# Will this change to a Trainium2 kernel pass its check?

The kernel runs 3 model parts in a row (eva02, sana, gemma270) on the 8 cores of one Trainium2 chip. It is written with Tile and Bass and kept as a source tree under src/, which a build step joins into one file. The check builds it, runs it in the instruction-level simulator with the race detector on, and compares the outputs with a reference. The source before the change passes.

## The change

~~~diff
--- a/src/common/turn.py
+++ b/src/common/turn.py
@@ -28,16 +28,22 @@
     mark = lane.mark(inst)
     m.bank_free(mark, bank)
     return mark
-def normalized(m, moments, x, x_at, z, out, pieces, scale, bias, again=()):
-    marks, done = {}, []
+def normal_blocks(m, moments, x, x_at, z, pieces):
+    ready, turned = [], []
     for ks, _, _ in pieces:
         a, b = ks[0] * 128, ks[-1] * 128 + 128
-        done.append(moments.rows(z[:, a:b], x[:, a:b], *(mark for at, mark in x_at if at < b)))
-    for (ks, bank, lane), ready in zip(pieces, done):
-        turned = blocks(m, bank, [z[:, k * 128 : (k + 1) * 128] for k in ks], [ready])
+        ready.append(moments.rows(z[:, a:b], x[:, a:b], *(mark for at, mark in x_at if at < b)))
+    for (ks, bank, _), mark in zip(pieces, ready):
+        turned.append(blocks(m, bank, [z[:, k * 128 : (k + 1) * 128] for k in ks], [mark]))
+    return turned
+def normal_out(m, turned, out, pieces, scale, bias, again=()):
+    marks = {}
+    for (ks, bank, lane), mark in zip(pieces, turned):
         places = [(i, k) for i, k in enumerate(ks)] + [(ks.index(b), k) for b, k in again if b in ks]
-        got = out_scaled(m, lane, bank, [(i * 128, out[:, k, :], scale(k), bias(k)) for i, k in places], turned)
+        got = out_scaled(m, lane, bank, [(i * 128, out[:, k, :], scale(k), bias(k)) for i, k in places], mark)
         marks |= {k: mark for (_, k), mark in zip(places, got)}
     in_turn = [k for together in zip_longest(*(ks for ks, _, _ in pieces)) for k in together if k is not None]
     return {k: marks[k] for k in in_turn + [k for _, k in again]}
+def normalized(m, moments, x, x_at, z, out, pieces, scale, bias, again=()):
+    return normal_out(m, normal_blocks(m, moments, x, x_at, z, pieces), out, pieces, scale, bias, again)
 
--- a/src/sana/layer.py
+++ b/src/sana/layer.py
@@ -12,11 +12,14 @@
     qkv.queries(m, L, cols)
     project.begin(m, L, rows, 0, 1)
     beside_state()
-def from_state(m, L, cols, rows, beside_norm):
+def from_state(m, L, rows, beside_norm):
     project.project(m, L, rows)
     back = beside_norm()
-    project.turned(m, L, cols)
-    m.stream.hold("s_down2", *L.h2T_at.values())
+    project.turn_own(m, L)
+    m.stream.hold("s_down2", L.h2T_turned[-1])
+    return back
+def sums(m, L, cols, rows, back):
+    project.share(m, L, cols)
     m.preload("Gelu_apprx_tanh")
     back()
     ffn.up(m, L, cols)
--- a/src/sana/project.py
+++ b/src/sana/project.py
@@ -32,10 +32,14 @@
         eps = m.const["eps_sana"] if c == C.CHUNKS - 1 else None
         L.x1_at.append((a, L.m2.leave(c, m.psum.bank(bank, C.CHUNK), L.x1[:, a:b], done, eps)))
         m.bank_free(L.x1_at[-1][1], bank)
-def turned(m, L, cols):
+PIECES = [((0, 1), 4), ((2, 3, 4), 6), ((5, 6, 7, 8), 5)]
+def pieces(m):
+    return [(ks, bank, lane) for (ks, bank), lane in zip(PIECES, (m.act, m.act, m.dve))]
+def turn_own(m, L):
+    L.h2T_turned = turn.normal_blocks(m, L.m2, L.x1, L.x1_at, L.z, pieces(m))
+def share(m, L, cols):
     m.act.wait(cols.ready)
     m.dve.wait(cols.ready)
-    pieces = [((0, 1), 4, m.act), ((2, 3, 4), 6, m.act), ((5, 6, 7, 8), 5, m.dve)]
-    L.h2T_at = turn.normalized(m, L.m2, L.x1, L.x1_at, L.z, L.hT, pieces, lambda k: cols.col("sana_g_m", k), lambda k: cols.col("sana_b_m", k))
+    L.h2T_at = turn.normal_out(m, L.h2T_turned, L.hT, pieces(m), lambda k: cols.col("sana_g_m", k), lambda k: cols.col("sana_b_m", k))
     L.peer_at = m.exchange.to_peer("s_hT", L.hT_peer, L.hT, list(L.h2T_at.values()))
 
--- a/src/schedule.py
+++ b/src/schedule.py
@@ -81,14 +81,15 @@
             return turn_keys([3], [7], m.act)
         there = []
         sana.to_state(m, S, scols, rows, E.y_at, beside_norm, lambda: gemma_tables.build(m, G, gcols))
-        m.stream.issue(upto="s_down1")
+        back = sana.from_state(m, S, rows, lambda: turn_keys((4, 5, 6), (7, 1, 2), m.dve, m.dve, m.dve))
+        m.stream.issue(upto="s_down3")
     with tc.manual_schedule(engines={mybir.EngineType.SP}):
         with m.section("y0_there"):
             m.exchange.await_at_first(there[0], y0_all)
         store(nc, m.pid, outs[0], y0_all, E.y)
-        with m.section("sana"):
-            sana.from_state(m, S, scols, rows, lambda: turn_keys((4, 5, 6), (7, 1, 2), m.dve, m.dve, m.dve))
-            m.stream.issue(upto="s_down3")
+        with m.section("sana_sums"):
+            sana.sums(m, S, scols, rows, back)
+            m.stream.issue(upto="g_q1k")
             load_cache(m, G, "v", [], [0])
             m.stream.issue()
         last_layer(m, S, G, outs, y1_all, rows)
~~~

## Review

The diff moves from_state ahead of the SP manual schedule in src/schedule.py and splits the normalisation into turn_own and share. What do the lines around the hunk at src/schedule.py line 81 do before and after that point, and which sections and engines do they run under?

~~~text
$ cat -n src/schedule.py | sed -n '30,108p'
30	    m.stream.plan(eva_loads(ins) + sana_loads(ins) + gemma_loads(ins))
31	    E = EvaPlan(m)
32	    S = SanaPlan(m, E.y)
33	    G = GemmaPlan(m, S.y)
34	    shelf = Shelf(m.sbuf, "c", "const")
35	    consts.place(m, shelf)
36	    biases = consts.Columns(m, shelf, "b", BIASES)
37	    cols = consts.Columns(m, shelf, "e", EVA_COLS)
38	    scols = consts.Columns(m, shelf, "s", SANA_COLS)
39	    gcols = consts.Columns(m, shelf, "g", gemma_cols())
40	    rows = consts.Rows(m, shelf, 2496)
41	    strided = consts.Strided(m, shelf, "eva02_g_a", "eva02_b_a")
42	    def turn_keys(groups, banks, *lanes):
43	        back = [cache.turn_keys(m, G, n, bank) for n, bank in zip(groups, banks)]
44	        return lambda: [write(lane) for write, lane in zip(back, lanes)]
45	    with m.section("eva02_sana"):
46	        consts.load(m, m.act)
47	        tokens.load_trig(m, E, m.act)
48	        tokens.load_tiles(m, E, lambda: strided.load(m.sp))
49	        m.preload("Sqrt")
50	        biases.clear()
51	        biases.load(m.sp)
52	        consts.build(m)
53	        hello = m.exchange.hello(m.const["ones_at"])
54	        eva02.begin(m, E)
55	        eva02.fill(m, E)
56	        eva02.projections(m, E, biases, strided)
57	        for x in (cols, scols, gcols, rows):
58	            x.clear()
59	        m.sp.wait(hello, m.exchange.sent["hT3"])
60	        small = [lambda: tokens.load_own(m, E), lambda: rows.load(m.sp, ROWS), lambda: cols.load(m.sp), lambda: scols.load(m.sp), lambda: gcols.load(m.sp)]
61	        for load, upto in zip(small, ("e_o0", "e_o1", "e_o2", "e_gate0", "e_up0")):
62	            m.stream.issue(upto=upto)
63	            load()
64	        load_cache(m, G, "k", [*E.z_at.values()])
65	        m.stream.issue(upto="e_up1")
66	        attend.run(m, E, lambda i, bank: cache.turn_keys(m, G, (7, 8, 0, 1)[i], bank))
67	        m.preload("Sqrt")
68	        project.trade(m, E, rows)
69	        warm.keep(m, 7, 5)
70	        cols.turn(4)
71	        scols.turn(7)
72	        gcols.turn(6)
73	        m.sp.wait(m.exchange.sent["mix"])
74	        m.stream.issue(upto="e_down3")
75	        take = lambda i, view, out, mark: norm_in.take(m, S, i, view, out, mark)
76	        at_end = lambda: sana_qkv.begin(m, rows, ("k", 0), ("k", 1))
77	        eva02.rest(m, E, cols, rows, take, lambda: turn_keys([2], [7], m.act), at_end)
78	        load_cache(m, G, "v", [E.v_done], [1])
79	        def beside_norm():
80	            there.append(m.exchange.to_first("y0", y0_all, E.y, [at for _, at in E.y_at]))
81	            return turn_keys([3], [7], m.act)
82	        there = []
83	        sana.to_state(m, S, scols, rows, E.y_at, beside_norm, lambda: gemma_tables.build(m, G, gcols))
84	        m.stream.issue(upto="s_down1")
85	    with tc.manual_schedule(engines={mybir.EngineType.SP}):
86	        with m.section("y0_there"):
87	            m.exchange.await_at_first(there[0], y0_all)
88	        store(nc, m.pid, outs[0], y0_all, E.y)
89	        with m.section("sana"):
90	            sana.from_state(m, S, scols, rows, lambda: turn_keys((4, 5, 6), (7, 1, 2), m.dve, m.dve, m.dve))
91	            m.stream.issue(upto="s_down3")
92	            load_cache(m, G, "v", [], [0])
93	            m.stream.issue()
94	        last_layer(m, S, G, outs, y1_all, rows)
95	def last_layer(m, S, G, outs, y1_all, rows):
96	    nc, wait, there = m.nc, m.exchange, []
97	    tail, cut = sana.finish(m, S, rows, G.y1_width), SANA.SPANS[2][0]
98	    with m.section("gemma270_scores"):
99	        m.preload("Sqrt")
100	        gemma.to_scores(m, G, tail, S.y_at, lambda: there.append(wait.to_first("y1", y1_all, S.y, S.y_at[0:3], slice(0, cut))))
101	    with m.section("gemma270_values"):
102	        gemma.from_scores(m, G, tail, lambda: wait.to_first("y1_last", y1_all, S.y, S.y_at[3:], slice(cut, None), there[0]))
103	    with m.section("y1_there"):
104	        wait.await_at_first(there[0], y1_all, 2)
105	    with m.section("gemma270_rest"):
106	        gemma.rest(m, G)
107	        wait.settle()
108	    for name, a, b in (("xm", 0, 80), ("parts", 80, 128)):
~~~

Lines 78 to 94 of src/schedule.py showed that project, turn_own and the s_down3 issue would now stand before await_at_first of y0, outside the SP manual schedule and inside section eva02_sana. From the names await_at_first and to_peer in the diff: how does src/common/exchange.py send, count and wait, and what must precede each?

~~~text
$ cat -n src/common/exchange.py | sed -n '1,80p'
1	from concourse.replica_groups import get_cc_xor_peer_info, get_hbm_peer
2	from src.common import order
3	from src.common.arena import FP32, WIDTH
4	ARMS, CORES = 128, 8
5	ENGINES = 8
6	def route_to_first(logical):
7	    peer = get_cc_xor_peer_info(logical, logical % CORES)
8	    mask, kept = peer.peer_dma_mask, 0
9	    for bit in range(16):
10	        if mask >> bit & 1 and kept.bit_count() < ENGINES:
11	            kept |= 1 << bit
12	    assert kept.bit_count() == ENGINES
13	    return peer.peer_pid, peer.peer_routing_id, kept
14	class Exchange:
15	    PAIR_ENGINES = 16
16	    def __init__(self, m):
17	        self.m = m
18	        self.at = 0
19	        self.sent = {}
20	    def box(self, name, shape, dtype):
21	        n = WIDTH[dtype]
22	        for d in shape[1:]:
23	            n *= d
24	        t = self.m.sbuf.place(name, shape, dtype, "mail", self.at)
25	        self.at += -(-n // 32) * 32
26	        return t
27	    def semaphores(self, name):
28	        return self.m.tc.alloc_semaphore(f"{name}_there"), self.m.tc.alloc_semaphore(f"{name}_here")
29	    def spread(self, name, out, in_, after, **pattern):
30	        m = self.m
31	        there, here = self.semaphores(name)
32	        m.pool.wait(*after)
33	        m.nc.gpsimd.remote_dma_broadcast_einops(out, in_, remote_sem=there, local_sem=here, **pattern)
34	        self.sent[name] = (here, m.nc.gpsimd.remote_dma_broadcast_local_sem_inc, None)
35	        return (there, 16, None)
36	    def hello(self, after):
37	        out = self.box("hello", [128, 8, 2], FP32)
38	        return self.spread("hello", out[0:16], self.m.const["zero"][0:16, 0:2], [after], repeat="R p c -> S p R c")
39	    def to_peer(self, name, out, in_, after):
40	        m, g = self.m, self.m.nc.gpsimd
41	        there, here = self.semaphores(name)
42	        m.pool.wait(*after)
43	        for arm in g.switch_core_id(n=ARMS):
44	            peer = get_hbm_peer(arm.pa)
45	            assert peer.peer_dma_mask.bit_count() == self.PAIR_ENGINES
46	            g.remote_dma(out, in_, there, here, peer.peer_pid, peer.peer_routing_id, peer.peer_dma_mask)
47	        self.sent[name] = (here, self.PAIR_ENGINES, None)
48	        return (there, self.PAIR_ENGINES, None)
49	    def to_first(self, name, whole, in_, after, cols=slice(None), there=None):
50	        m, g = self.m, self.m.nc.gpsimd
51	        there, here = there or m.tc.alloc_semaphore(f"{name}_there"), m.tc.alloc_semaphore(f"{name}_here")
52	        m.pool.wait(*after)
53	        for arm in g.switch_core_id(n=ARMS):
54	            rank = arm.logical % CORES
55	            if rank:
56	                g.remote_dma(order.blocks(whole)[rank][:, cols], in_[:, cols], there, here, *route_to_first(arm.logical))
57	            else:
58	                g.sem_inc(here, ENGINES)
59	        self.sent[name] = (here, ENGINES, None)
60	        m.named.append(whole)
61	        return there
62	    def await_at_first(self, there, whole, parts=1):
63	        m, s = self.m, self.m.nc.sync
64	        total = (CORES - 1) * ENGINES * parts
65	        s.wait_ge(there, (m.pid == 0) * total)
66	        s.clobber_nop([s.lower_ap(whole)])
67	        m.also[m.sp.mark(s.nop())] = [whole]
68	    def pass_after(self, mark, whole):
69	        m, s = self.m, self.m.nc.sync
70	        m.sp.wait(mark)
71	        s.keepalive_nop([s.lower_ap(whole)])
72	        m.also[m.sp.mark(s.nop())] = [whole]
73	    def settle(self, *arrivals):
74	        self.m.pool.wait(*self.sent.values(), *arrivals)
~~~

Lines 28 to 67 of src/common/exchange.py showed that each send waits on the pool queue for its after marks and that y0 is awaited on SP. The diff splits project.turned and its comment-free hunk omits the rest: which banks and buffers do project and turned of src/sana/project.py take before the split?

~~~text
$ cat -n src/sana/project.py | sed -n '1,45p'
1	from concourse import mybir
2	from src.common import dense, turn
3	from src.common.norm import Moments
4	from src.sana import config as C, mix, plan
5	OP = mybir.AluOpType
6	BANKS = (6, 7, 0)
7	def begin(m, L, rows, *chunks):
8	    for c in chunks:
9	        a, b = c * C.CHUNK, (c + 1) * C.CHUNK
10	        spans = [(lo, hi) for lo, hi in ((a, min(b, C.Y_WIDTH)), (C.Y_WIDTH, b)) if lo < hi]
11	        y = [(lo - a, m.const["eye"], L.y0[:, lo % C.Y_WIDTH : lo % C.Y_WIDTH + hi - lo]) for lo, hi in spans]
12	        dense.begin(m, BANKS[c], C.CHUNK, rows.row("sana_b_o", a, b), *y)
13	def tiles(m, L, c, ks):
14	    w, last = plan.weights(m, "o", c * C.CHUNK, (c + 1) * C.CHUNK), ks[-1] == C.KT - 1
15	    done = dense.group(m, BANKS[c], C.CHUNK, lambda k: L.mixT[:, k, :], w, ks, None, lambda k: L.mixT_at[k], first=False, last=last)
16	    if last and c == C.CHUNKS - 1:
17	        plan.read(m, "o", done)
18	    return done
19	def project(m, L, rows):
20	    pieces = mix.shares(m, L)
21	    next(pieces)
22	    for a, b in mix.PIECES[:-1]:
23	        next(pieces)
24	        tiles(m, L, 0, range(a, b))
25	    next(pieces, None)
26	    L.m2, L.x1_at = Moments(m, L.shelf, "s_m2", C.CHUNKS), []
27	    for c, bank in enumerate(BANKS):
28	        a, b = c * C.CHUNK, (c + 1) * C.CHUNK
29	        done = tiles(m, L, c, range(C.KT) if c else range(*mix.PIECES[-1]))
30	        if c == 0:
31	            begin(m, L, rows, 2)
32	        eps = m.const["eps_sana"] if c == C.CHUNKS - 1 else None
33	        L.x1_at.append((a, L.m2.leave(c, m.psum.bank(bank, C.CHUNK), L.x1[:, a:b], done, eps)))
34	        m.bank_free(L.x1_at[-1][1], bank)
35	def turned(m, L, cols):
36	    m.act.wait(cols.ready)
37	    m.dve.wait(cols.ready)
38	    pieces = [((0, 1), 4, m.act), ((2, 3, 4), 6, m.act), ((5, 6, 7, 8), 5, m.dve)]
39	    L.h2T_at = turn.normalized(m, L.m2, L.x1, L.x1_at, L.z, L.hT, pieces, lambda k: cols.col("sana_g_m", k), lambda k: cols.col("sana_b_m", k))
40	    L.peer_at = m.exchange.to_peer("s_hT", L.hT_peer, L.hT, list(L.h2T_at.values()))
~~~

The diff holds s_down2 on the last of h2T_turned in place of the values of h2T_at. Which lines of src name s_down, the hold method, or the place calls and offsets that decide which memory s_down2 and s_down3 overwrite?

~~~text
$ grep -rnE 's_down|def hold|def issue|\.hold\(|\.place\(|Shelf\(|g_q1k' src
src/sana/mix.py:12:    m.stream.hold("s_up2", m.exchange.sent["state"])
src/sana/layer.py:19:    m.stream.hold("s_down2", *L.h2T_at.values())
src/sana/plan.py:15:        w = Shelf(m.sbuf, "s", "work")
src/sana/plan.py:26:        w2 = Shelf(m.sbuf, "s", "work", mark)
src/sana/plan.py:31:        w3 = Shelf(m.sbuf, "s", "work", mark)
src/sana/plan.py:58:        out.append(Load(f"s_down{i}", parts))
src/sana/ffn.py:32:    rhs = lambda k: m.stream.use_all(f"s_down{k // 3}", C.D)[rows(k), k % 3, cols]
src/sana/ffn.py:36:            m.stream.done(f"s_down{i}", mark)
src/schedule.py:34:    shelf = Shelf(m.sbuf, "c", "const")
src/schedule.py:35:    consts.place(m, shelf)
src/schedule.py:84:        m.stream.issue(upto="s_down1")
src/schedule.py:91:            m.stream.issue(upto="s_down3")
src/common/arena.py:45:        t = self.sbuf.place(f"{self.prefix}_{name}", shape, dtype, self.region, self.at)
src/common/stream.py:14:        ring = m.sbuf.place("ring", [128, arena.SLOTS, arena.SLOT_BYTES // 2], BF16, "ring", 0)
src/common/stream.py:45:    def hold(self, name, *marks):
src/common/stream.py:47:    def issue(self, upto=None):
src/common/exchange.py:24:        t = self.m.sbuf.place(name, shape, dtype, "mail", self.at)
src/gemma270/plan.py:10:        self.k = s.place("g_k", [128, C.SEQS, C.TILES, 2, 128], BF16, "early", 0)
src/gemma270/plan.py:11:        self.v = s.place("g_v", [128, C.SEQS, C.TILES, 2, 128], BF16, "early", 17408)
src/gemma270/plan.py:12:        w = Shelf(s, "g", "work", 33792)
src/gemma270/plan.py:34:        Load("g_q1k", [(0, [128, 5, 384], ktiles(w["q"], 640, 1024)), (1920, [128, 5, 256], ktiles(w["k"], 0, 256))]),
src/gemma270/qkv.py:28:    sources = (m.stream.use("g_q0"), 5), (m.stream.use("g_q1k", 0), 3), (m.stream.use("g_q1k", 1), 2)
src/eva02/plan.py:10:        w = self.shelf = Shelf(s, "e", "work")
src/eva02/plan.py:31:        f = Shelf(s, "f", "work")
~~~

src/sana/layer.py line 19 and src/sana/mix.py line 12 are the hold sites, and the old issue up to s_down1 stood before project. Hazards to decide: slot reuse by s_down loads, h2T banks 4, 6 and 5 held longer, SP queue order. How does src/common/stream.py place loads, keep slots and emit waits?

~~~text
$ cat -n src/common/stream.py | sed -n '1,80p'
1	from src.common import arena
2	from src.common.arena import BF16
3	def ktiles(w, a, b, rows=None):
4	    lo, hi = rows or (0, w.shape[0])
5	    return w[lo:hi, a:b].rearrange("(k p) n -> p k n", p=128)
6	class Load:
7	    def __init__(self, name, parts):
8	        self.name, self.parts = name, parts
9	        self.ready = self.freed = self.slot = None
10	        self.after = ()
11	class Stream:
12	    def __init__(self, m):
13	        self.m = m
14	        ring = m.sbuf.place("ring", [128, arena.SLOTS, arena.SLOT_BYTES // 2], BF16, "ring", 0)
15	        self.slots = [ring[:, i, :] for i in range(arena.SLOTS)]
16	        self.sems = [m.tc.alloc_semaphore(f"slot{i}") for i in range(arena.SLOTS)]
17	        self.level = [0] * arena.SLOTS
18	        self.loads, self.issued, self.by_name = [], 0, {}
19	    def plan(self, loads):
20	        for load in loads:
21	            i = len(self.loads)
22	            load.slot = i % arena.SLOTS
23	            self.level[load.slot] += 16 * len(load.parts)
24	            load.ready = (self.sems[load.slot], self.level[load.slot], None)
25	            self.loads.append(load)
26	            self.by_name[load.name] = load
27	    def view(self, load, part):
28	        at, shape, _ = load.parts[part]
29	        n = 1
30	        for d in shape[1:]:
31	            n *= d
32	        flat = self.slots[load.slot][0 : shape[0], at : at + n]
33	        return flat if len(shape) == 2 else flat.rearrange("p (a b) -> p a b", b=shape[2])
34	    def use(self, name, part=0):
35	        load = self.by_name[name]
36	        self.m.pe.wait(load.ready)
37	        return self.view(load, part)
38	    def use_all(self, name, n):
39	        load = self.by_name[name]
40	        self.m.pe.wait(load.ready)
41	        tiles = sum(shape[1] for _, shape, _ in load.parts)
42	        return self.slots[load.slot][:, 0 : tiles * n].rearrange("p (k n) -> p k n", n=n)
43	    def done(self, name, mark):
44	        self.by_name[name].freed = mark
45	    def hold(self, name, *marks):
46	        self.by_name[name].after = marks
47	    def issue(self, upto=None):
48	        lane = self.m.sp
49	        while self.issued < len(self.loads):
50	            i = self.issued
51	            load = self.loads[i]
52	            if i >= arena.SLOTS:
53	                lane.wait(self.loads[i - arena.SLOTS].freed)
54	            lane.wait(*load.after)
55	            for part, (_, _, source) in enumerate(load.parts):
56	                source = source(self.m) if callable(source) else source
57	                lane.e.dma_start(out=self.view(load, part), in_=source).then_inc(self.sems[load.slot], 16)
58	            self.issued += 1
59	            if load.name == upto:
60	                return
~~~

The grep pointed to the hold of s_up2 on the state send at src/sana/mix.py line 12. The lines of src/sana/project.py call mix.shares and use mix.PIECES. What does shares wait for, on which engines, and does the hold of s_up2 come before or after the moved issue?

~~~text
$ cat -n src/sana/mix.py | sed -n '1,65p'
1	from concourse import mybir
2	from src.common import turn, warm
3	from src.sana import config as C
4	OP = mybir.AluOpType
5	def trade(m, L):
6	    return m.exchange.spread("shares", L.shares, L.part, [L.part_at], rearrange="R p (S c) -> S p R c")
7	def total(m, L, got):
8	    m.dve.wait(got)
9	    with m.nc.allow_low_precision("the sum is fp32, the result is a matmul operand"):
10	        inst = m.nc.vector.tensor_reduce(L.total, L.shares.rearrange("p r c -> p c r"), mybir.AxisListType.X, OP.add)
11	    L.state_at = m.exchange.spread("state", L.state, L.total, [m.dve.mark(inst)], repeat="R p c -> S p (R c)")
12	    m.stream.hold("s_up2", m.exchange.sent["state"])
13	PIECES = ((0, 2), (2, 4), (4, 6), (6, 9))
14	def shares(m, L):
15	    v, t = m.nc.vector, m.nc.tensor
16	    warm.keep(m, 5, 3)
17	    m.pe.wait(L.state_at, L.qT_at)
18	    for j in range(4):
19	        m.bank_wait(j)
20	    for g in range(C.GROUPS):
21	        for j in range(4):
22	            rows, at = slice(32 * j, 32 * j + 32), slice(g * C.WITH_SUM, (g + 1) * C.WITH_SUM)
23	            inst = t.matmul(m.psum.bank(j)[:, at], L.qT[rows, g, :], L.state[rows, at], start=True, stop=True)
24	    sums = m.psum.banks(0, 4)[:, :, 0 : C.STATE].rearrange("p j (g e) -> p j g e", e=C.WITH_SUM)
25	    m.dve.wait(m.pe.mark(inst))
26	    warm.keep(m, 5, 4)
27	    m.dve.wait(m.dve.mark(v.tensor_scalar(L.den, sums[:, :, :, C.HEAD], C.MIX_EPS, None, OP.add)))
28	    m.dve.wait(m.dve.mark(v.reciprocal(L.den, L.den)))
29	    out = L.mix.rearrange("p (g j e) -> p j g e", j=4, e=C.HEAD)
30	    L.mixT_at = []
31	    for i, (a, b) in enumerate(PIECES):
32	        over, bank = L.den[:, :, a:b].unsqueeze(3).to_broadcast([128, 4, b - a, C.HEAD]), 4 + i % 2
33	        mark = m.dve.mark(v.tensor_tensor(out[:, :, a:b, :], sums[:, :, a:b, 0 : C.HEAD], over, OP.mult))
34	        turned = turn.blocks(m, bank, [L.mix[:, k * 128 : (k + 1) * 128] for k in range(a, b)], [mark])
35	        src = m.psum.half_words(bank, (b - a) * 128).rearrange("p (k t) -> p k t", t=128)
36	        L.mixT_at += [turn.out_plain(m, m.act, L.mixT[:, a:b, :], src, bank, turned)] * (b - a)
37	        m.bank_free(mark if b == C.KT else None, 0, 1, 2, 3)
38	        yield
~~~

The grep showed the SanaPlan shelves at src/sana/plan.py lines 15, 26 and 31 and the s_down loads at line 58. Where do hT, hT_peer, z, x1 and y0 lie, what lies over them, and in which order do the loads stand?

~~~text
$ cat -n src/sana/plan.py | sed -n '8,75p'
8	def read(m, n, mark):
9	    for i in range(3):
10	        m.stream.done(f"s_{n}{i}", mark)
11	class Plan:
12	    def __init__(self, m, y0):
13	        self.y0, self.y_at = y0, []
14	        assert y0.tensor.manual_sbuf_range[0] == region_start("work") + Y0_AT
15	        w = Shelf(m.sbuf, "s", "work")
16	        self.z = w.put("z", [128, C.D], BF16)
17	        self.hT = w.put("hT", [128, C.KT, 128], BF16)
18	        self.x1 = w.put("x1", [128, C.D], FP32)
19	        self.mix = w.put("mix", [128, C.D], BF16)
20	        self.mixT = w.put("mixT", [128, C.KT, 128], BF16)
21	        self.part = w.put("part", [128, 8 * C.SHARE], FP32)
22	        self.total = w.put("total", [128, C.SHARE], BF16)
23	        self.den = w.put("den", [128, 4, C.GROUPS], FP32)
24	        self.shelf = w
25	        mark = w.at + 1024
26	        w2 = Shelf(m.sbuf, "s", "work", mark)
27	        self.k = w2.put("k", [128, C.D], BF16)
28	        self.v = w2.put("v", [128, C.HEADS, C.WITH_SUM], BF16)
29	        self.qT = w2.put("qT", [128, C.KT, 128], BF16)
30	        assert w2.at <= Y0_AT, w2.at
31	        w3 = Shelf(m.sbuf, "s", "work", mark)
32	        self.hidT = w3.put("hidT", [128, 2, C.HID_KT, 128], BF16)
33	        self.y = w3.put("y", [128, C.D], BF16)
34	        self.sent = w3.put("sent", [128, C.D], BF16)
35	        assert w3.at <= Y0_AT, w3.at
36	        self.hT_peer = m.exchange.box("s_hT_peer", [128, C.KT, 128], BF16)
37	        self.part_peer = m.exchange.box("s_part_peer", [128, C.D], BF16)
38	        self.shares = m.exchange.box("s_shares", [128, 8, C.SHARE], FP32)
39	        self.state = m.exchange.box("s_state", [128, 8 * C.SHARE], BF16)
40	def loads(ins):
41	    w = {k: ins["sana_w_" + k] for k in ("q", "k", "v", "o", "mup", "mdown")}
42	    out = []
43	    for n in "kvqo":
44	        for i in range(3):
45	            out.append(Load(f"s_{n}{i}", [(0, [128, 3, C.D], ktiles(w[n][i * 384 : (i + 1) * 384, :], 0, C.D))]))
46	    up, down = (w[n][0 : C.D if n == "mup" else C.BOTH, 0 : C.BOTH if n == "mup" else C.D].rearrange("(k p) n -> p k n", p=128) for n in ("mup", "mdown"))
47	    mine = lambda m: m.pid % 2 * C.SHARED_KT
48	    for c, (a, b) in enumerate(C.UP):
49	        parts = [(0, [128, C.KT, b - a], lambda m, a=a, n=b - a: up[:, :, bass.ds(mine(m) * 128 + a, n)])]
50	        if c == len(C.UP) - 1:
51	            parts.append((C.KT * (b - a), [128, C.KT, C.REST], ktiles(w["mup"], C.BOTH, C.HIDDEN)))
52	        out.append(Load(f"s_up{c}", parts))
53	    for i in range(4):
54	        n = min(3, C.SHARED_KT - 3 * i)
55	        parts = [(0, [128, n, C.D], lambda m, i=i, n=n: down[:, bass.ds(mine(m) + 3 * i, n), :])]
56	        if i == 3:
57	            parts.append((n * C.D, [C.REST, 1, C.D], w["mdown"][C.BOTH : C.HIDDEN, :].unsqueeze(1)))
58	        out.append(Load(f"s_down{i}", parts))
59	    return out
~~~

The lines showed that mix.shares uses banks 0 to 5, that the send sets the s_up2 hold, likely inside the to_state path, and that hT has its own bytes after z. Banks and marks now cross from section eva02_sana to sana_sums through y0_there. Where in src/common are section, bank_free, bank_wait and SLOTS defined?

~~~text
$ grep -rnE 'def |SLOTS|named|\.also|keepalive|clobber|tile_critical|class ' src/common
src/common/turn.py:5:def blocks(m, bank, sources, after=()):
src/common/turn.py:13:def out_scaled(m, lane, bank, pieces, after):
src/common/turn.py:25:def out_plain(m, lane, dst, src, bank, after):
src/common/turn.py:31:def normalized(m, moments, x, x_at, z, out, pieces, scale, bias, again=()):
src/common/norm.py:5:def root(m, out, x, eps, after, scale=1.0):
src/common/norm.py:8:def invert(m, out, after):
src/common/norm.py:11:def over_root(m, out, x, eps, after, scale=1.0):
src/common/norm.py:13:class Moments:
src/common/norm.py:14:    def __init__(self, m, shelf, name, pieces):
src/common/norm.py:19:    def piece(self, i, view, *after):
src/common/norm.py:23:    def join(self, eps):
src/common/norm.py:28:    def invert(self):
src/common/norm.py:30:    def close(self, eps):
src/common/norm.py:33:    def leave(self, i, view, out, after, eps=None):
src/common/norm.py:39:    def rows(self, out, in_, *after):
src/common/warm.py:1:def keep(m, bank, count, *after):
src/common/arena.py:5:SLOT_BYTES, SLOTS = 7168, 15
src/common/arena.py:8:    "ring": SLOT_BYTES * SLOTS,
src/common/arena.py:13:def region_start(name):
src/common/arena.py:20:class Sbuf:
src/common/arena.py:21:    def __init__(self, nc):
src/common/arena.py:26:    def place(self, name, shape, dtype, region, offset):
src/common/arena.py:34:    def touched(self, instructions):
src/common/arena.py:38:class Shelf:
src/common/arena.py:39:    def __init__(self, sbuf, prefix, region, offset=0):
src/common/arena.py:41:    def put(self, name, shape, dtype):
src/common/arena.py:48:class Psum:
src/common/arena.py:49:    def __init__(self, nc):
src/common/arena.py:52:    def bank(self, b, cols=512):
src/common/arena.py:54:    def banks(self, b, n):
src/common/arena.py:56:    def half_words(self, b, cols=1024):
src/common/stream.py:3:def ktiles(w, a, b, rows=None):
src/common/stream.py:6:class Load:
src/common/stream.py:7:    def __init__(self, name, parts):
src/common/stream.py:11:class Stream:
src/common/stream.py:12:    def __init__(self, m):
src/common/stream.py:14:        ring = m.sbuf.place("ring", [128, arena.SLOTS, arena.SLOT_BYTES // 2], BF16, "ring", 0)
src/common/stream.py:15:        self.slots = [ring[:, i, :] for i in range(arena.SLOTS)]
src/common/stream.py:16:        self.sems = [m.tc.alloc_semaphore(f"slot{i}") for i in range(arena.SLOTS)]
src/common/stream.py:17:        self.level = [0] * arena.SLOTS
(116 lines in all)
~~~

src/common/arena.py line 5 showed 15 slots, so down2 reuses the slot 15 loads earlier, the third s_k load if UP has three pieces. The listing was cut before the machine. Where in src are section, bank_free, bank_wait and lane.wait defined, and who uses bank_wait, also and named?

~~~text
$ grep -rnE 'def (section|bank_free|bank_wait|preload|wait|mark|turn_keys|load_cache|store|await_|clear|turn|load|begin|up|beside)\b|tile_critical|\.also|\.named|bank_wait\(|^    UP|^UP|keepalive|manual_schedule' src
src/sana/mix.py:19:        m.bank_wait(j)
src/sana/config.py:10:UP = [(a, min(a + CHUNK, 128 * SHARED_KT)) for a in range(0, 128 * SHARED_KT, CHUNK)]
src/sana/project.py:7:def begin(m, L, rows, *chunks):
src/sana/ffn.py:7:def up(m, L, cols):
src/sana/qkv.py:10:def begin(m, rows, *which):
src/sana/qkv.py:43:        m.bank_wait(bank)
src/schedule.py:18:def store(nc, pid, out, sent, own, a=0, b=128):
src/schedule.py:42:    def turn_keys(groups, banks, *lanes):
src/schedule.py:85:    with tc.manual_schedule(engines={mybir.EngineType.SP}):
src/common/turn.py:7:    m.bank_wait(bank)
src/common/warm.py:3:    m.bank_wait(bank)
src/common/machine.py:12:    def mark(self, inst):
src/common/machine.py:19:    def wait(self, *marks):
src/common/machine.py:55:    def section(self, name):
src/common/machine.py:61:        with self.tc.tile_critical(name=name, done=done):
src/common/machine.py:62:            self.also, self.named = {}, []
src/common/machine.py:65:            mine = [*self.sbuf.touched(body), self.psum.t[:], *self.named]
src/common/machine.py:69:            for (sem, value, _), tensors in self.also.items():
src/common/machine.py:71:    def preload(self, function):
src/common/machine.py:73:    def bank_wait(self, bank):
src/common/machine.py:75:    def bank_free(self, mark, *banks):
src/common/consts.py:22:def load(m, lane):
src/common/consts.py:43:    def clear(self):
src/common/consts.py:45:    def load(self, lane, names):
src/common/consts.py:68:    def clear(self):
src/common/consts.py:70:    def load(self, lane):
src/common/consts.py:87:    def turn(self, bank):
src/common/consts.py:90:        m.bank_wait(bank)
src/common/consts.py:104:    def load(self, lane):
src/common/dense.py:5:        m.bank_wait(bank)
src/common/dense.py:13:def begin(m, bank, cols, *terms):
src/common/dense.py:14:    m.bank_wait(bank)
src/common/dense.py:20:    m.bank_wait(bank)
src/common/exchange.py:60:        m.named.append(whole)
src/common/exchange.py:67:        m.also[m.sp.mark(s.nop())] = [whole]
src/common/exchange.py:71:        s.keepalive_nop([s.lower_ap(whole)])
src/common/exchange.py:72:        m.also[m.sp.mark(s.nop())] = [whole]
src/gemma270/project.py:8:    m.bank_wait(2)
src/gemma270/rms.py:5:    m.bank_wait(bank)
src/gemma270/plan.py:40:def load_cache(m, L, n, after, seqs=range(C.SEQS)):
(69 lines in all)
~~~

The listing put section, mark, wait, bank_wait and bank_free in src/common/machine.py and also showed a keepalive use in src/common/exchange.py. The count of UP pieces remains unshown. What does a section end wait for, which tensors does it declare, and do engine counts or semaphores cross its border?

~~~text
$ cat -n src/common/machine.py | sed -n '1,80p'
1	from contextlib import contextmanager
2	from concourse import mybir
3	from src.common import arena
4	class Lane:
5	    def __init__(self, tc, engine, name):
6	        self.e = engine
7	        self.sem = tc.alloc_semaphore(f"{name}_count")
8	        self.n, self.seen, self.section = 0, {}, None
9	    def enter(self, section):
10	        self.n, self.section = 0, section
11	        self.seen = {k: v for k, v in self.seen.items() if k[1] is None}
12	    def mark(self, inst):
13	        inst.then_inc(self.sem, 1)
14	        self.n += 1
15	        return (self.sem, self.n, self.section)
16	    @property
17	    def so_far(self):
18	        return (self.sem, self.n, self.section)
19	    def wait(self, *marks):
20	        for m in marks:
21	            if isinstance(m, list):
22	                self.wait(*m)
23	            elif m is not None and m[2] in (None, self.section):
24	                sem, value, section = m
25	                key = (id(sem), section)
26	                if self.seen.get(key, 0) < value:
27	                    self.e.wait_ge(sem, value)
28	                    self.seen[key] = value
29	class Batch:
30	    def __init__(self, tc, name):
31	        self.sem = tc.alloc_semaphore(name)
32	        self.n = 0
33	    def add(self, lane, out, in_):
34	        lane.e.dma_start(out=out, in_=in_).then_inc(self.sem, 16)
35	        self.n += 16
36	    @property
37	    def all(self):
38	        return (self.sem, self.n, None)
39	class Machine:
40	    def __init__(self, tc, ins):
41	        nc = tc.nc
42	        self.tc, self.nc, self.ins = tc, nc, ins
43	        self.pe = Lane(tc, nc.tensor, "pe")
44	        self.act = Lane(tc, nc.scalar, "act")
45	        self.dve = Lane(tc, nc.vector, "dve")
46	        self.pool = Lane(tc, nc.gpsimd, "pool")
47	        self.sp = Lane(tc, nc.sync, "sp")
48	        self.lanes = (self.pe, self.act, self.dve, self.pool, self.sp)
49	        self.sbuf = arena.Sbuf(nc)
50	        self.psum = arena.Psum(nc)
51	        self.const = {}
52	        self.stream = None
53	        self.exchange = None
54	    @contextmanager
55	    def section(self, name):
56	        done = {}
57	        for lane in self.lanes:
58	            lane.enter(name)
59	        self.psum.free = [None] * 8
60	        before = {i.name for i in self.nc.all_instructions()}
61	        with self.tc.tile_critical(name=name, done=done):
62	            self.also, self.named = {}, []
63	            yield self
64	            body = [i for i in self.nc.all_instructions() if i.name not in before]
65	            mine = [*self.sbuf.touched(body), self.psum.t[:], *self.named]
66	            for lane in self.lanes[:4]:
67	                if lane.n:
68	                    done[(lane.sem, lane.n)] = mine
69	            for (sem, value, _), tensors in self.also.items():
70	                done[(sem, value)] = tensors
71	    def preload(self, function):
72	        self.nc.scalar.preload_act_table(getattr(mybir.ActivationFunctionType, function))
73	    def bank_wait(self, bank):
74	        self.pe.wait(self.psum.free[bank])
75	    def bank_free(self, mark, *banks):
76	        for b in banks:
77	            self.psum.free[b] = mark
~~~

src/common/machine.py lines 19 to 28 and 55 to 69 showed that marks of another section are ignored, bank frees are cleared, and a section end covers four lane counts. Hence bytes of x1, mix and mixT lose a section border before their first write. Which eva02 shelves and sends could lie under them?

~~~text
$ grep -rnE '\.put\(|Shelf\(|exchange|Y0_AT|m\.dve\.wait|remote|bank_free|m\.act\.wait' src/eva02
src/eva02/norm_in.py:29:    L.hT_at[C.SLOTS + i] = m.exchange.to_peer(f"hT{i}", L.hT[:, C.SLOTS + i, :, :], L.hT[:, i, :, :], marks)
src/eva02/norm_in.py:40:    m.dve.wait(L.sums_at["v"], given.ready)
src/eva02/norm_in.py:42:    m.bank_free(L.bias_at, bank)
src/eva02/layer.py:108:        m.bank_free(L.y_at[-1][1], bank)
src/eva02/project.py:8:    L.recv_at = m.exchange.spread("mix", L.recv, L.mixT, L.mixT_at, rearrange="R p (S t) -> S p R t")
src/eva02/project.py:25:        m.bank_free(L.x1_at[-1][1], bank)
src/eva02/project.py:27:    m.act.wait(cols.ready)
src/eva02/project.py:28:    m.dve.wait(cols.ready)
src/eva02/project.py:32:    peer = m.exchange.to_peer("zT", L.zT[1], L.zT[0], list(own.values()))
src/eva02/rope.py:10:    m.dve.wait(L.trig_at[i])
src/eva02/rope.py:23:        m.act.wait(m.pe.mark(inst))
src/eva02/rope.py:25:        m.bank_free(L.tables_at[g], bank)
src/eva02/rope.py:33:    m.dve.wait(raw, L.tables_at[first // C.SLOTS], L.bias_at)
src/eva02/rope.py:38:    m.act.wait(raw, L.bias_at, L.beside_read)
src/eva02/rope.py:41:    m.bank_free(copied, bank)
src/eva02/rope.py:59:    m.bank_free(L.arm_at[n, first], bank)
src/eva02/plan.py:10:        w = self.shelf = Shelf(s, "e", "work")
src/eva02/plan.py:11:        self.trigT = w.put("trigT", [128, 2, C.TOKENS], BF16)
src/eva02/plan.py:12:        self.t = w.put("t", [128, 3, 2, 512], BF16)
src/eva02/plan.py:13:        self.beside = w.put("beside", [128, 512], BF16)
src/eva02/plan.py:14:        self.z0 = w.put("z0", [128, 2, C.D], BF16)
src/eva02/plan.py:15:        self.bias = w.put("bias", [128, 3], FP32)
src/eva02/plan.py:16:        self.arm = {"q": w.put("qa", [128, C.TOKENS], BF16), "k": w.put("ka", [128, C.TOKENS], BF16)}
src/eva02/plan.py:17:        self.peaks = w.put("peaks", [128, C.TOKENS], BF16)
src/eva02/plan.py:18:        self.spread = w.put("spread", [128, 8, 128], BF16)
src/eva02/plan.py:19:        self.minus = w.put("minus", [128, 128], BF16)
src/eva02/plan.py:20:        self.va = w.put("va", [128, 8, 2, 66], BF16)
src/eva02/plan.py:21:        self.p = w.put("p", [128, 3, C.TOKENS], BF16)
src/eva02/plan.py:23:        self.peak = w.put("peak", [128, 8, 2, 2], FP32)
src/eva02/plan.py:24:        self.over = w.put("over", [128, 8, 2], FP32)
src/eva02/plan.py:25:        self.mix = w.put("mix", [128, 8, 128], BF16)
src/eva02/plan.py:26:        self.trig = w.put("trig", [128, 2, 8, 32], BF16)
src/eva02/plan.py:30:        self.recv = m.exchange.box("e_recv", [128, 8, 128], BF16)
src/eva02/plan.py:31:        f = Shelf(s, "f", "work")
src/eva02/plan.py:32:        self.x1 = f.put("x1", [128, C.D], FP32)
src/eva02/plan.py:33:        self.z = f.put("z", [128, C.D], BF16)
src/eva02/plan.py:34:        self.zT = [f.put("zT", [128, C.KT, 128], BF16), m.exchange.box("f_zT_peer", [128, C.KT, 128], BF16)]
src/eva02/plan.py:35:        self.silu = f.put("silu", [128, 2, C.CHUNK], FP32)
src/eva02/plan.py:36:        self.hid = f.put("hid", [128, 2, C.HID], FP32)
src/eva02/plan.py:37:        self.zh = f.put("zh", [128, 2, C.HID], BF16)
(67 lines in all)
~~~

The eva02 listing showed f shelf bytes in the work region and the zT send, whose receipt the later exchanges likely order; the mixT placement was not shown. The bank border before mix.shares is now gone. Which src lines read or free PSUM banks, so that banks 0 to 5 are free when shares starts?

~~~text
$ grep -rnE 'bank_free\(|psum\.(bank|banks|half_words)\(|part_at =|qT_at =|qT_at, |warm\.keep\(' src
src/sana/mix.py:16:    warm.keep(m, 5, 3)
src/sana/mix.py:23:            inst = t.matmul(m.psum.bank(j)[:, at], L.qT[rows, g, :], L.state[rows, at], start=True, stop=True)
src/sana/mix.py:24:    sums = m.psum.banks(0, 4)[:, :, 0 : C.STATE].rearrange("p j (g e) -> p j g e", e=C.WITH_SUM)
src/sana/mix.py:26:    warm.keep(m, 5, 4)
src/sana/mix.py:35:        src = m.psum.half_words(bank, (b - a) * 128).rearrange("p (k t) -> p k t", t=128)
src/sana/mix.py:37:        m.bank_free(mark if b == C.KT else None, 0, 1, 2, 3)
src/sana/project.py:33:        L.x1_at.append((a, L.m2.leave(c, m.psum.bank(bank, C.CHUNK), L.x1[:, a:b], done, eps)))
src/sana/project.py:34:        m.bank_free(L.x1_at[-1][1], bank)
src/sana/ffn.py:22:                src = m.psum.bank(bank)[rows(k), i * 128 : (i + 1) * 128]
src/sana/ffn.py:25:            m.bank_free(L.hidT_at[g][k], bank)
src/sana/qkv.py:23:        mark = m.act.mark(m.nc.scalar.activation(L.k[:, c * C.CHUNK : (c + 1) * C.CHUNK], m.psum.bank(c, C.CHUNK), ACT.Relu, bias=m.const["zero"][:, 0:1]))
src/sana/qkv.py:24:        m.bank_free(mark, c)
src/sana/qkv.py:33:        src = m.psum.bank(3 + c, C.CHUNK).rearrange("p (h e) -> p h e", e=C.HEAD)
src/sana/qkv.py:35:        m.bank_free(L.v_at[c], 3 + c)
src/sana/qkv.py:46:        out = m.psum.bank(bank)[32 * j : 32 * j + 32, g * C.WITH_SUM : (g + 1) * C.WITH_SUM]
src/sana/qkv.py:51:        L.part_at = m.dve.mark(m.nc.vector.tensor_copy(L.part[:, a:b], m.psum.bank(bank)[:, a:b]))
src/sana/qkv.py:52:        m.bank_free(L.part_at, bank)
src/sana/qkv.py:54:    L.qT_at = []
src/sana/qkv.py:62:            src = m.psum.bank(c)[:, t * 128 : (t + 1) * 128]
src/sana/qkv.py:64:        m.bank_free(mark, c)
src/schedule.py:69:        warm.keep(m, 7, 5)
src/common/turn.py:8:    out = m.psum.half_words(bank)
src/common/turn.py:17:        src = m.psum.half_words(bank)[rows[0] if rows else slice(0, 128), at : at + dst.shape[1]]
src/common/turn.py:23:    m.bank_free(marks[-1], bank)
src/common/turn.py:29:    m.bank_free(mark, bank)
src/common/warm.py:5:        inst = m.nc.tensor.matmul(m.psum.bank(bank), m.const["hot"][:, 0, :], m.const["spare_row"], start=True, stop=True)
src/common/warm.py:6:    m.bank_free(m.pe.mark(inst), bank)
src/common/machine.py:75:    def bank_free(self, mark, *banks):
src/common/consts.py:91:        out = m.psum.half_words(bank, self.total)
src/common/consts.py:95:        m.bank_free(self.ready, bank)
src/common/dense.py:3:    out = m.psum.bank(bank, cols)
src/common/dense.py:16:    m.nc.tensor.matmul(m.psum.bank(bank, cols), hot, row, start=True, stop=False, skip_group_check=True)
src/common/dense.py:18:        m.nc.tensor.matmul(m.psum.bank(bank)[:, at : at + rhs.shape[1]], lhs, rhs, start=False, stop=False, skip_group_check=True)
src/common/dense.py:25:            out = m.psum.bank(bank)[0 : w.shape[1], i * 128 : (i + 1) * 128]
src/common/pair.py:10:        done = lane.mark(copy(self.tile[:, a:b], m.psum.bank(bank, b - a)))
src/common/pair.py:11:        m.bank_free(done, bank)
src/common/pair.py:20:        return m.pe.mark(m.nc.tensor.matmul(m.psum.bank(bank, b - a), m.const["eye"], self.box[:, a:b], start=False, stop=True, skip_group_check=True))
src/common/pair.py:23:    done = m.dve.mark(m.nc.vector.tensor_tensor(y[:, a:b], m.psum.bank(bank)[:, a - first : b - first], x[:, a:b], OP.add))
src/common/pair.py:24:    m.bank_free(done, bank)
src/gemma270/project.py:12:            inst = t.matmul(m.psum.bank(2)[:, 2 * j : 2 * j + 2], w[:, j * 128 : (j + 1) * 128], L.mix[:, k, :], start=k == 0, stop=k == 7)
(126 lines in all)
~~~

The listing was cut at 40 lines but showed frees after the printed reads in src/sana/qkv.py lines 24, 35, 52 and 64, in warm.py and in turn.py. The other bank users, the banks of other normalized callers and the readers of zT sends were not shown. Does the check pass despite those open points?

## Verdict

1. The change puts project, turn_own and the issue up to s_down3 before y0_there; sharing, key write-back and FFN follow in sana_sums.
2. Banks: the border reset psum.free (machine.py 59). Now mix.py 18-19 waits on banks 0 to 3, and qkv.py 24, 35, 52, 64, warm.py 6 and turn.py 23, 29 record frees. Unprinted bank users remain open.
3. Banks 4, 6, 5 and keys in 7, 1, 2 cross the border. Lane.wait drops old-section marks (machine.py 23), but lines 65-68 declare all of PSUM with the final PE count. How Tile enforces this was not read.
4. Bytes: sana x1 likely covers eva02 zT[0] by shelf order. The zT send's readers are likely ordered by the shares and state exchanges, whose receive marks have section None (exchange.py 35) and are waited on at mix.py 8 (shares) and 17 (state). This is open for the race detector.
5. Ring: stream.py 53 waits for the load 15 places earlier. Down2 and down3 likely reuse slots whose readers end in to_state. The hold on h2T_turned is in the same section. SP order to y0 stays acyclic on the printed lines.
6. normalized now turns every piece before any output. That is safe for distinct banks, as sana's 4, 6, 5; other callers stay open.
7. The largest risk is step 4, then step 6. Both likely hold, so the kernel likely passes.

Forecast: passes.

## The check

~~~text
tile_stack_eva02_sana_gemma270.py: 43 modules, 2053 lines
Relative error of output 0 in the simulator: 4.591e-03
Relative error of output 1 in the simulator: 4.178e-03
Relative error of output 2 in the simulator: 5.570e-03
1 passed
~~~

## What the pass rests on

The run passed with relative errors of at most 5.570e-03, so no open hazard fired. The diff keeps key blocks in banks 7, 1 and 2 and h2T blocks in 4, 6 and 5 over the border. Which lines define turn_keys, and how do the key blocks take and give back a bank?

~~~text
$ grep -rnE . src/gemma270/cache.py
1:from src.common import turn
2:from src.gemma270 import config as C
3:WHOLE = C.TILES // 4
4:LAST = C.SEQS * WHOLE
5:def turn_keys(m, L, group, bank):
6:    if group < LAST:
7:        b, t = group // WHOLE, group % WHOLE * 4
8:        place, there = L.k[:, b, t : t + 4, :, :], [L.kv_at["k", b]]
9:    else:
10:        place, there = L.k[:, :, C.TILES - 1, :, :], [L.kv_at["k", b] for b in range(C.SEQS)]
11:    n = place.shape[1]
12:    done = turn.blocks(m, bank, [place[:, i, f, :] for i in range(n) for f in range(2)], there)
13:    src = m.psum.half_words(bank, n * 256).rearrange("p (t f e) -> p t f e", f=2, e=128)
14:    dst = place
15:    def back(lane):
16:        L.keys_at = getattr(L, "keys_at", []) + [turn.out_plain(m, lane, dst, src, bank, done)]
17:    return back
~~~

The diff calls blocks for all pieces before any output. What does blocks in src/common/turn.py write to a bank, and does out_scaled wait for anything beyond the given mark, so that a changed bank shows as wrong values or as a race?

~~~text
$ cat -n src/common/turn.py | sed -n '1,50p'
1	from itertools import zip_longest
2	from concourse import mybir
3	OP = mybir.AluOpType
4	ACT = mybir.ActivationFunctionType
5	def blocks(m, bank, sources, after=()):
6	    m.pe.wait(m.const["eye_at"], *after)
7	    m.bank_wait(bank)
8	    out = m.psum.half_words(bank)
9	    for i, src in enumerate(sources):
10	        n = src.shape[1]
11	        inst = m.nc.tensor.transpose(out[0:n, i * 128 : i * 128 + src.shape[0]], src, m.const["eye"][0 : src.shape[0], 0 : src.shape[0]])
12	    return m.pe.mark(inst)
13	def out_scaled(m, lane, bank, pieces, after):
14	    lane.wait(after)
15	    marks = []
16	    for at, dst, scale, bias, *rows in pieces:
17	        src = m.psum.half_words(bank)[rows[0] if rows else slice(0, 128), at : at + dst.shape[1]]
18	        if lane is m.act:
19	            inst = m.nc.scalar.activation(dst, src, ACT.Identity, bias=bias, scale=scale)
20	        else:
21	            inst = m.nc.vector.tensor_scalar(dst, src, scale, bias, OP.mult, OP.add)
22	        marks.append(lane.mark(inst))
23	    m.bank_free(marks[-1], bank)
24	    return marks
25	def out_plain(m, lane, dst, src, bank, after):
26	    lane.wait(after)
27	    inst = m.nc.scalar.copy(dst, src) if lane is m.act else m.nc.vector.tensor_copy(dst, src)
28	    mark = lane.mark(inst)
29	    m.bank_free(mark, bank)
30	    return mark
31	def normal_blocks(m, moments, x, x_at, z, pieces):
32	    ready, turned = [], []
33	    for ks, _, _ in pieces:
34	        a, b = ks[0] * 128, ks[-1] * 128 + 128
35	        ready.append(moments.rows(z[:, a:b], x[:, a:b], *(mark for at, mark in x_at if at < b)))
36	    for (ks, bank, _), mark in zip(pieces, ready):
37	        turned.append(blocks(m, bank, [z[:, k * 128 : (k + 1) * 128] for k in ks], [mark]))
38	    return turned
39	def normal_out(m, turned, out, pieces, scale, bias, again=()):
40	    marks = {}
41	    for (ks, bank, lane), mark in zip(pieces, turned):
42	        places = [(i, k) for i, k in enumerate(ks)] + [(ks.index(b), k) for b, k in again if b in ks]
43	        got = out_scaled(m, lane, bank, [(i * 128, out[:, k, :], scale(k), bias(k)) for i, k in places], mark)
44	        marks |= {k: mark for (_, k), mark in zip(places, got)}
45	    in_turn = [k for together in zip_longest(*(ks for ks, _, _ in pieces)) for k in together if k is not None]
46	    return {k: marks[k] for k in in_turn + [k for _, k in again]}
47	def normalized(m, moments, x, x_at, z, out, pieces, scale, bias, again=()):
48	    return normal_out(m, normal_blocks(m, moments, x, x_at, z, pieces), out, pieces, scale, bias, again)
~~~

The lines showed that turn_keys fills its bank with done by PE and reads it in back, and that nothing marks a bank as taken between these two. Safety then rests on h2T banks apart from 7, 1 and 2. What does the check report when the last h2T piece takes bank 7 instead of bank 5?

Key groups 4, 5 and 6 lie in banks 7, 1 and 2 until back() writes them out in sana_sums, and turn.blocks records no claim on a bank. The choice of bank 5 for h2T blocks 5 to 8 keeps them apart. With bank 7, turn_own passes bank_wait(7) on an older free, and its four transposes overwrite half of key group 4. PE order and the section border order all accesses, so share reads correct h2T, while back() copies h2T into g_k. The failure should be wrong values in the Gemma output.

~~~diff
--- a/src/sana/project.py
+++ b/src/sana/project.py
@@ -32,7 +32,7 @@
         eps = m.const["eps_sana"] if c == C.CHUNKS - 1 else None
         L.x1_at.append((a, L.m2.leave(c, m.psum.bank(bank, C.CHUNK), L.x1[:, a:b], done, eps)))
         m.bank_free(L.x1_at[-1][1], bank)
-PIECES = [((0, 1), 4), ((2, 3, 4), 6), ((5, 6, 7, 8), 5)]
+PIECES = [((0, 1), 4), ((2, 3, 4), 6), ((5, 6, 7, 8), 7)]
 def pieces(m):
     return [(ks, bank, lane) for (ks, bank), lane in zip(PIECES, (m.act, m.act, m.dve))]
 def turn_own(m, L):
~~~

Wrong values: the build and the race detector should accept the kernel, outputs 0 and 1 should keep their errors near 4.6e-03 and 4.2e-03, and output 2 should fail the comparison because part of key group 4 likely holds h2T blocks.

~~~text
tile_stack_eva02_sana_gemma270.py: 43 modules, 2053 lines
Relative error of output 0 in the simulator: 4.591e-03
Relative error of output 1 in the simulator: 4.178e-03
Relative error of output 2 in the simulator: 1.133e-01
E   AssertionError: relative error 1.132845e-01 > 2e-2 in output 2
E   assert 0.1132844958544323 < 0.02
1 failed
~~~

## Why

In the changed kernel, turn_keys in src/gemma270/cache.py fills PSUM banks 7, 1 and 2, and turn_own in src/sana/project.py then fills 4, 6 and 5. In sana_sums, share reads 4, 6 and 5 and back() reads 7, 1 and 2. turn.blocks waits on the bank's last recorded free and records no claim, so separate banks keep both sets intact. Moving the last h2T piece from bank 5 to 7 left the printed errors of outputs 0 and 1 unchanged and raised output 2's from 5.570e-03 to 1.133e-01. The runs do not isolate the section border, the s_down2 hold or the reuse of older bytes. Carry away: with key blocks waiting in bank 7 for back(), h2T blocks 5 to 8 in bank 5 passed; in bank 7 they spoiled output 2.

Read before the verdict: src/schedule.py:30-108, src/common/exchange.py:1-80, src/sana/project.py:1-45, src/common/stream.py:1-80, src/sana/mix.py:1-65, src/sana/plan.py:8-75, src/common/machine.py:1-80.
